# Will this change to a Trainium2 kernel pass its check?

The kernel runs 3 model parts in a row (internlm, longf, tinymoe) on the 8 cores of one Trainium2 chip. It is written with Tile and Bass and kept as a source tree under src/, which a build step joins into one file. The check builds it, runs it in the instruction-level simulator with the race detector on, and compares the outputs with a reference. The source before the change passes.

## The change

~~~diff
--- a/src/common/stream.py
+++ b/src/common/stream.py
@@ -1,17 +1,21 @@
-RING, SHORT = 16, 1024
+from math import prod
+RING, SHORT, BIG = 16, 1024, 2**15
 class Stream:
     def __init__(self, nc, tc):
         self.nc, self.ring = nc, [tc.alloc_semaphore(f"ring{n}") for n in range(RING)]
-        self.numbers, self.next, self.window = {}, 0, RING
+        self.numbers, self.next, self.window, self.big = {}, 0, RING, []
     def book(self, name, count):
         assert name not in self.numbers, name
         self.numbers[name] = range(self.next, self.next + count)
         self.next += count
         return self.numbers[name]
     def start(self, n, dst, src, cut=None):
-        for back in {RING, self.window}:
-            if n >= back:
-                self.nc.sync.wait_ge(self.ring[(n - back) % RING], 16 * ((n - back) // RING + 1))
+        if n >= RING:
+            self.there(self.nc.sync, n - RING)
+        if prod(dst.shape) >= BIG:
+            if self.window < RING and len(self.big) >= self.window:
+                self.there(self.nc.sync, self.big[-self.window])
+            self.big.append(n)
         self.nc.sync.dma_start(dst, src, max_dma_last_dim=cut).then_inc(self.ring[n % RING], 16)
     def load(self, name, *parts, cut=None):
         for n, (dst, src) in zip(self.book(name, len(parts)), parts):
@@ -21,6 +25,7 @@
             for part in range(len(self.numbers[name])):
                 self.wait_part(engine, name, part)
     def wait_part(self, engine, name, part):
-        n = self.numbers[name][part]
+        self.there(engine, self.numbers[name][part])
+    def there(self, engine, n):
         engine.wait_ge(self.ring[n % RING], 16 * (n // RING + 1))
 
--- a/src/order/attention.py
+++ b/src/order/attention.py
@@ -8,17 +8,12 @@
 def sp(k):
     plan.load(k)
     plan.load_output(k)
+    k.here = k.nc.sync.partition_id() == 0
     lplan.load_heads(k)
     mplan.load_small(k)
-    lplan.load_small(k)
     plan.load_rest(k)
-    k.stream.window = 2
+    k.stream.window = 3
     mplan.load_pieces(k, 0, 1)
-    lplan.load_output(k)
-    lplan.load_up(k)
-    lplan.load_down(k)
-    mplan.load_pieces(k, 1, 3)
-    k.here = k.nc.sync.partition_id() == 0
 def pe(k):
     warm.ones_pe(k, 8, 6)
     turn.pe(k, 0)
--- a/src/order/longf.py
+++ b/src/order/longf.py
@@ -5,7 +5,11 @@
 from src.tinymoe import gates
 from src.tinymoe import plan as mplan
 def sp(k):
-    mplan.load_pieces(k, 3, 4)
+    plan.load_output(k)
+    plan.load_small(k)
+    plan.load_up(k)
+    plan.load_down(k)
+    mplan.load_pieces(k, 1, 4)
 def pe(k):
     first.begin_pe(k, 1)
     first.early_pe(k)
--- a/src/order/mlp.py
+++ b/src/order/mlp.py
@@ -1,4 +1,4 @@
-from src.common import warm
+from src.common import stream, warm
 from src.internlm import deliver
 from src.internlm import output as first
 from src.longf import finish, mlp, output, parts, plan, scatter
@@ -7,7 +7,7 @@
 def sp(k):
     mplan.load_pieces(k, 4, 8)
     enter.sent_sp(k, (0, 1, 2))
-    k.stream.window = 16
+    k.stream.window = stream.RING
 def pe(k):
     first.late_pe(k)
     output.begin_pe(k)
~~~

## Review

The diff moves loads of longf from src/order/attention.py to src/order/longf.py and rewrites the wait in Stream.start. Where are stream, window, here and the load functions of the plans defined and called across src/?

~~~text
$ grep -rnE 'def load|load_[a-z]+\(|\.window|k\.here|stream\.|Stream\(' src
src/tinymoe/gates.py:6:    k.stream.wait(dve, "gates")
src/tinymoe/down.py:21:            k.stream.wait_part(pe, f"piece{j}", f)
src/tinymoe/experts.py:14:    parts = len(k.stream.numbers[f"piece{j}"])
src/tinymoe/experts.py:16:        k.stream.wait_part(pe, f"piece{j}", n)
src/tinymoe/plan.py:31:def load_small(k):
src/tinymoe/plan.py:32:    k.stream.load("gates", (k.t.gt, k.ins["tinymoe_gates"][:]))
src/tinymoe/plan.py:33:    k.stream.load("gm", (k.t.gm, k.ins["tinymoe_g_m"].rearrange("(p c) -> p c", c=CHUNKS)))
src/tinymoe/plan.py:42:def load_parts(k, j, lo, hi):
src/tinymoe/plan.py:47:        k.stream.book(name, len(parts))
src/tinymoe/plan.py:48:    for n, part in list(zip(k.stream.numbers[name], parts))[lo:hi]:
src/tinymoe/plan.py:49:        k.stream.start(n, *part, 2 * SHORT if 0 < j < 3 else SHORT if j < EARLY else None)
src/tinymoe/plan.py:50:def load_pieces(k, lo, hi):
src/tinymoe/plan.py:52:        load_parts(k, j, 0, CHUNKS)
src/tinymoe/enter.py:72:    k.stream.wait(dve, "gm")
src/main.py:32:    k.stream = stream.Stream(nc, tc)
src/main.py:48:                last = nc.sync.dma_start(*stores[n], cond=k.here)
src/internlm/turn.py:7:    k.stream.wait(pe, f"x{i}")
src/internlm/turn.py:18:        k.stream.wait(dve, "gain")
src/internlm/norm.py:9:    k.stream.wait(a, f"x{i}")
src/internlm/output.py:15:        k.stream.wait(pe, "xo", "wo_first")
src/internlm/output.py:18:        k.stream.wait(pe, "wo_rest")
src/internlm/project.py:14:                k.stream.wait_part(pe, w, c // 8)
src/internlm/project.py:23:        k.stream.wait(dve, "turn")
src/internlm/plan.py:19:def load(k):
src/internlm/plan.py:20:    t, ins, load = k.t, k.ins, k.stream.load
src/internlm/plan.py:27:    numbers = {w: k.stream.book(w, 2) for w in ("wk", "wv")}
src/internlm/plan.py:30:            k.stream.start(numbers[w][h], *half(getattr(t, w), "w_" + w[1], h))
src/internlm/plan.py:38:def load_output(k):
src/internlm/plan.py:40:    numbers = k.stream.book("xo", 4), k.stream.book("wo_first", 4)
src/internlm/plan.py:48:            k.stream.start(j, *part)
src/internlm/plan.py:49:def load_rest(k):
src/internlm/plan.py:50:    w, numbers = k.ins["internlm_w_o"].rearrange("(c p) n -> p c n", p=128), k.stream.book("wo_rest", 8)
src/internlm/plan.py:54:            k.stream.start(j, k.t.wo[:, c : c + 4, to + a : to + a + n // 2], w[:, c : c + 4, lo + a : lo + a + n // 2])
src/common/stream.py:5:        self.numbers, self.next, self.window = {}, 0, RING
src/common/stream.py:12:        for back in {RING, self.window}:
src/common/stream.py:16:    def load(self, name, *parts, cut=None):
src/order/experts.py:6:    plan.load_pieces(k, 8, 15)
src/order/longf.py:8:    mplan.load_pieces(k, 3, 4)
src/order/mlp.py:8:    mplan.load_pieces(k, 4, 8)
src/order/mlp.py:10:    k.stream.window = 16
(75 lines in all)
~~~

The grep placed Stream at src/main.py:32, the loads of pieces at src/tinymoe/plan.py:42-52 and a conditional store using k.here at src/main.py:48; longf's own definitions fell outside the printed lines. In which order does src/main.py run the order modules, and what else do its lines put on sync after the stream?

~~~text
$ cat -n src/main.py | sed -n '1,70p'
1	from contextlib import nullcontext
2	from types import SimpleNamespace
3	from src import schedule
4	from src.common import arena, consts, stream
5	from src.common.types import BF
6	from src.internlm import plan as internlm
7	from src.longf import plan as longf
8	from src.tinymoe import plan as tinymoe
9	EIGHT = ("core_a", "core_b", "hbm")
10	FOUR = ("core_b", "hbm")
11	def input_shard_spec():
12	    return {
13	        **{f"internlm_{n}": (None, EIGHT) for n in ("w_q", "w_k", "w_v")},
14	        **{f"longf_{n}": (None, FOUR) for n in ("w_q", "w_k", "w_v", "w_up")}, "longf_w_down": (FOUR, None),
15	        **{f"longf_{n}": (FOUR,) for n in ("b_q", "b_k", "b_v", "b_up")},
16	        **{f"tinymoe_{n}": (EIGHT, None, None) for n in ("w_gate", "w_up", "w_down")}, "tinymoe_gates": (None, EIGHT),
17	    }
18	def section(k, name, programs, begun, outputs):
19	    k.t.used.clear()
20	    done = {}
21	    with k.tc.tile_critical(name=name, done=done):
22	        if begun:
23	            k.nc.sync.nop().then_inc(begun, 1)
24	        for program in programs:
25	            program(k)
26	        if begun:
27	            done[begun, 1] = [k.every, *(k.t.tensors[n] for n in sorted(k.t.used - set(outputs)))]
28	        done.update({(sem, 1): [k.t.tensors[n]] for n, sem in outputs.items()})
29	def tile_stack_internlm_longf_tinymoe_kernel(tc, ins, outs):
30	    nc = tc.nc
31	    k = SimpleNamespace(nc=nc, tc=tc, ins=ins, outs=outs)
32	    k.stream = stream.Stream(nc, tc)
33	    k.t = arena.place(nc, {**consts.PLACES, **internlm.PLACES, **longf.PLACES, **tinymoe.PLACES})
34	    k.bank, k.bank16, k.every = arena.banks(nc)
35	    k.t.tensors |= {n: nc.dram_tensor(n + "_rows", list(out.shape), BF)[:] for n, out in zip(("y0", "y1"), outs)}
36	    sems = {n: tc.alloc_semaphore(n, fresh=True) for n in internlm.REMOTE + longf.REMOTE + tinymoe.REMOTE}
37	    sems |= {n: tc.alloc_semaphore(n) for n in internlm.LOCAL + longf.LOCAL + tinymoe.LOCAL + internlm.SENT + longf.SENT + tinymoe.SENT}
38	    sems |= {n: tc.alloc_semaphore(n) for n in schedule.SEMAPHORES}
39	    k.s = SimpleNamespace(**sems)
40	    first, rest = slice(0, 480), slice(480, 640)
41	    stores = {"y0 first": (outs[0][first], k.t.tensors["y0"][first]), "y0 rest": (outs[0][rest], k.t.tensors["y0"][rest])}
42	    stores |= {n: (out[:], k.t.tensors[n]) for n, out in zip(("y1", "y2"), outs[1:])}
43	    last = None
44	    for name, programs, begun, outputs, stored in schedule.SECTIONS:
45	        section(k, name, programs, begun and getattr(k.s, begun), {n: getattr(k.s, sem) for n, sem in outputs.items()})
46	        for n in stored:
47	            with tc.issue_after(last.ins) if last else nullcontext():
48	                last = nc.sync.dma_start(*stores[n], cond=k.here)
~~~

The lines show that section puts a sync nop incrementing begun ahead of its programs (lines 22-23), and conditional sync stores follow sections (lines 46-48); the module order comes from schedule.SECTIONS at line 44. Which sections exist, in which order are they listed, and which has a begun semaphore?

~~~text
$ cat -n src/schedule.py | sed -n '1,60p'
1	from src.order import attention, experts, longf, mlp
2	SECTIONS = (
3	    ("attention", attention.PROGRAMS, "go1", {}, ()),
4	    ("longf", longf.PROGRAMS, "go2", {}, ()),
5	    ("mlp", mlp.PROGRAMS, "go3", {}, ()),
6	    ("experts", experts.PROGRAMS, "go4", {"y2": "y2d"}, ()),
7	    ("arrival", experts.ARRIVAL, None, {"y0": "y0d"}, ("y0 first",)),
8	    ("last", experts.LAST, None, {"y1": "y1d"}, ("y0 rest", "y1", "y2")),
9	)
10	SEMAPHORES = ("go1", "go2", "go3", "go4", "y0d", "y1d", "y2d")
~~~

src/schedule.py:2-9 gives the section order: attention, longf, mlp, experts, arrival, last; src/main.py:33 places the tiles of tinymoe.PLACES. Where do the tiles that load_pieces fills lie, how many parts has each piece, and what waits stand ahead of a load in load_parts (src/tinymoe/plan.py:42)?

~~~text
$ cat -n src/tinymoe/plan.py | sed -n '1,56p'
1	from src.common.arena import LAST, R1, R2, R4, SLOTS
2	from src.common.stream import SHORT
3	from src.common.types import BF, F32
4	from src.internlm.config import TILES
5	from src.tinymoe.config import CHUNKS, PIECES
6	PLACES = {
7	    "h": (R1 + 41600, (128, 3, 12, 32), BF), "y2": (R2 + 28288, (96, 1536), BF), "part": (R2 + 3712, (128, 12, 96), BF),
8	    "sg": (R2 + 19072, (128, 2, 4, 96), F32), "hid3": (R2 + 12928, (128, 2, 4, 96), BF),
9	    "got": (R4, (128, 8, 96), BF), "goth": (R4 + 1536, (64, 8, 96), BF), "gm": (R4 + 6400, (128, 12), BF), "gt": (R4 + 6432, (96, 5), BF),
10	    "gtf": (R4 + 6464, (96, 5), F32), "gb": (R4 + 6496, (128, 5, 96), F32), "xn": (R4 + 8416, (128, 384), BF), "hown": (R4 + 9184, (64, 12, 32), BF), "hx": (R1 + 14464, (64, 3, 12, 32), BF),
11	    "tb": (R4 + 9952, (96, 192), BF), "onesf": (LAST, (64, 64), F32), "pickr": (LAST + 256, (64, 32), F32), "picked": (LAST + 384, (64, 12, 32), BF), "diag": (R2 + 19072, (96, 5, 96), BF),
12	    **{f"piece{j}": (SLOTS[j % len(SLOTS)], (128, 4, 1536) if kind == "down" else (128, 12, 512), BF) for j, (kind, _) in enumerate(PIECES)},
13	}
14	LOCAL = "gp gq rq xs hp hw hr hs mg mu sl sb hd dw yy pd pa sm su".split()
15	REMOTE = [*(f"x5r{r}" for r in range(3)), "x6r0", "x6r1", "x7r"]
16	SENT = ["x5s", "x6s", "x7s"]
17	EARLY = 8
18	def room(k, j):
19	    s = k.s
20	    if j == 0:
21	        return [(s.tx, 6), (s.sq, 9)]
22	    if j < 3:
23	        return [(s.tx, 2 * TILES), (s.sq, 3 * TILES), (s.acc, TILES)]
24	    if j == 3:
25	        return [(s.pv, 10)]
26	    if j < 7:
27	        return [(s.oo, 2)]
28	    if j < 10:
29	        return [(s.lo, 1), (s.up, 3), (s.dn, 2)][: j - 6]
30	    return [(s.mg, 1), (s.mu, 1), (s.mg, 2), (s.mu, 2), (s.dw, 1)][j - 10 : j - 9]
31	def load_small(k):
32	    k.stream.load("gates", (k.t.gt, k.ins["tinymoe_gates"][:]))
33	    k.stream.load("gm", (k.t.gm, k.ins["tinymoe_g_m"].rearrange("(p c) -> p c", c=CHUNKS)))
34	def parts_of(k, j):
35	    kind, e = PIECES[j]
36	    dst, src = getattr(k.t, f"piece{j}"), k.ins["tinymoe_w_" + kind][e]
37	    if kind == "down":
38	        src, step = src.rearrange("(f p) n -> p f n", p=128), 1
39	    else:
40	        src, step = src.rearrange("(p c) n -> p c n", c=CHUNKS), 2 if j < EARLY else 4
41	    return [(dst[:, c : c + step], src[:, c : c + step]) for c in range(0, dst.shape[1], step)]
42	def load_parts(k, j, lo, hi):
43	    name, parts = f"piece{j}", parts_of(k, j)
44	    if lo == 0:
45	        for sem, value in room(k, j):
46	            k.nc.sync.wait_ge(sem, value)
47	        k.stream.book(name, len(parts))
48	    for n, part in list(zip(k.stream.numbers[name], parts))[lo:hi]:
49	        k.stream.start(n, *part, 2 * SHORT if 0 < j < 3 else SHORT if j < EARLY else None)
50	def load_pieces(k, lo, hi):
51	    for j in range(lo, hi):
52	        load_parts(k, j, 0, CHUNKS)
~~~

The diff also moves longf's load_output, load_small, load_up and load_down, and src/main.py:7 names their module. Where do these longf tiles lie, and which waits guard their loads?

~~~text
$ cat -n src/longf/plan.py | sed -n '1,60p'
1	from src.common.arena import C, R2
2	from src.common.stream import SHORT
3	from src.common.types import BF, F32
4	from src.longf.config import B_3, B_K, B_Q, B_V, HALF
5	PLACES = {
6	    "q": (R2, (128, 2, 256), BF), "kk": (R2 + 1024, (128, 2, 384), BF), "vv": (R2 + 2560, (128, 3, 192), BF),
7	    "lx": (R2 + 3712, (128, 2, 2, 3, 128), BF), "lown": (R2 + 8320, (128, 2, 3, 64), BF), "lmix": (R2 + 9088, (64, 3, 256), BF),
8	    "mixo": (R2 + 10624, (128, 6, 64), BF), "tmp": (R2 + 11392, (128, 384), F32), "x1": (R2 + 12928, (128, 384), F32),
9	    "x1b": (R2 + 14464, (128, 384), BF), "x1T": (R2 + 15232, (128, 3, 2, 64), BF), "xg": (R2 + 16000, (128, 4, 3, 2, 64), BF), "hid": (R2 + 19072, (128, 6, 256), BF),
10	    "part2": (R2 + 22144, (128, 2, 768), BF), "w3": (R2 + 22144, (128, 6, 128), BF), "got2": (R2 + 28288, (128, 4, 384), BF), "x1l": (R2 + 31360, (128, 384), BF),
11	    "y1b": (R2 + 34432, (128, 384), BF), "rows": (R2 + 35200, (128, 1536), BF), "vec": (R2 + 38272, (128, 4, 384), BF),
12	    "bn": (R2 + 41408, (128, 6), F32), "mv": (R2 + 41440, (128, 2), F32),
13	    "ln": (R2 + 41472, (128, 8), F32),
14	    "wq2": (C, (128, 6, 192), BF), "wk2": (C + 2304, (128, 6, 192), BF), "wv2": (C + 4608, (128, 6, 192), BF), "wo2": (C + 6912, (128, 6, 768), BF),
15	    "wu": (C + 16128, (128, 6, 768), BF), "wd": (C + 25344, (128, 6, 768), BF),
16	}
17	LOCAL = "lk lq ld la xl wj lo st pr rs ct xb xf xt xv up ge dn dc dd zz yb".split()
18	REMOTE = [*(f"x2r{l}{b}" for l in range(2) for b in range(3)), "x2h", *(f"x{n}{r}" for n in ("3r", "4b") for r in range(4)), "x4r", "y1r"]
19	SENT = ["x2s", "x2hs", "x3s", "x4s", "x4bs", "y1s"]
20	def load_heads(k):
21	    by_chunk = lambda n: k.ins["longf_" + n].rearrange("(h p c) n -> p h c n", h=2, c=3)
22	    heads = [(dst.rearrange("p (h c) n -> p h c n", h=2), by_chunk(n)) for dst, n in ((k.t.wq2, "w_q"), (k.t.wk2, "w_k"), (k.t.wv2, "w_v"))]
23	    k.stream.load("heads", *heads)
24	    parts = ((B_V, "b_v", 0, 192), (B_Q, "b_q", 0, 192), (B_K, "b_k", 0, 128), (B_3 + 64, "b_k", 128, 192))
25	    k.stream.load("biases", *((k.t.rows[64:65, at : at + hi - lo], k.ins["longf_" + n][lo:hi].unsqueeze(0)) for at, n, lo, hi in parts))
26	def load_small(k):
27	    t, ins = k.t, k.ins
28	    row = lambda n, lo, hi: ins["longf_" + n][lo:hi].unsqueeze(0)
29	    half = lambda n, h: row(n, HALF * h, HALF * h + HALF).to_broadcast([64, HALF])
30	    k.stream.load("bo", (t.rows[0:1, 768:1536], row("b_o", 0, 768)))
31	    k.stream.load("vec", *((t.vec[64 * h : 64 * h + 64, j], half(n, h)) for j, n in enumerate(("g_a", "b_a", "g_m", "b_m")) for h in range(2)))
32	    k.stream.load("bup", (t.rows[0:1, 0:768], row("b_up", 0, 768)))
33	    k.stream.load("bdown", (t.rows[32:33, 0:768], row("b_down", 0, 768)))
34	def load_rows(k, name, dst, source):
35	    src = k.ins["longf_" + source].rearrange("(c p) n -> p c n", p=128)
36	    k.stream.load(name, *((dst[:, c], src[:, c]) for c in range(6)), cut=SHORT)
37	def load_output(k):
38	    load_rows(k, "wo2", k.t.wo2, "w_o")
39	def load_up(k):
40	    load_rows(k, "wu", k.t.wu, "w_up")
41	def load_down(k):
42	    load_rows(k, "wd", k.t.wd, "w_down")
~~~

Section order is attention, longf, mlp, experts, arrival, last; tinymoe room waits (src/tinymoe/plan.py:18-30) guard pieces besides the waits in Stream.start. Open hazards: a reader in attention that names a load not yet booked, a longf reader lacking its own wait, aliasing, a blocked sync. Which longf readers wait for which names?

~~~text
$ grep -rnE 'stream\.wait|numbers\[|t\.vec|t\.rows|t\.wo2|t\.wu|t\.wd' src/longf
src/longf/output.py:9:    k.stream.wait(pe, "bo", "wo2")
src/longf/output.py:14:        pe.matmul(y[h], t.ones[0:1, 0:64], t.rows[0:1, 768 + HALF * h : 768 + HALF * h + HALF], start=True, stop=False, skip_group_check=True)
src/longf/output.py:24:            last = pe.matmul(y[h], t.mixo[:, c], t.wo2[:, c, HALF * h : HALF * h + HALF], start=False, stop=c == CHUNKS - 1, skip_group_check=True)
src/longf/output.py:30:    k.stream.wait(dve, "vec")
src/longf/output.py:34:    layernorm.centre_dve(k, y, t.vec[:, 0])
src/longf/output.py:35:    layernorm.scale_dve(k, 0, 1, t.x1b, t.vec[:, 1]).then_inc(s.xb, 1)
src/longf/output.py:37:    layernorm.scale_dve(k, 0, 1, k.t.x1, k.t.vec[:, 1]).then_inc(k.s.xf, 1)
src/longf/mlp.py:29:        k.stream.wait(pe, "bup", "wu")
src/longf/mlp.py:34:        pe.matmul(acc[:, 256 * f : 256 * f + 256], t.rows[0:1, lo : lo + 128], ones, start=f == 0, stop=False, skip_group_check=True)
src/longf/mlp.py:39:        pairs = ((t.wu[:, c, lo : lo + 128], t.xg[:, :, c % 3, c // 3]) for c in range(CHUNKS))
src/longf/mlp.py:54:            k.stream.wait(pe, "bdown", "wd")
src/longf/mlp.py:58:            pe.matmul(y[:, lo:hi], t.quarter[32:33, :], t.rows[32:33, lo:hi], start=True, stop=False, skip_group_check=True)
src/longf/mlp.py:62:            last = pe.matmul(y[:, lo:hi], t.hid[:, f, 128 * tile : 128 * tile + 128], t.wd[:, f, lo:hi], start=False, stop=f == HIDDEN - 1, skip_group_check=True)
src/longf/project.py:8:    k.stream.wait(g, "heads")
src/longf/project.py:14:        k.stream.wait(pe, "heads", "biases")
src/longf/project.py:18:    ones, row = t.ones[64:65, :], lambda at, lo, hi: t.rows[64:65, at + lo : at + hi]
src/longf/plan.py:25:    k.stream.load("biases", *((k.t.rows[64:65, at : at + hi - lo], k.ins["longf_" + n][lo:hi].unsqueeze(0)) for at, n, lo, hi in parts))
src/longf/plan.py:30:    k.stream.load("bo", (t.rows[0:1, 768:1536], row("b_o", 0, 768)))
src/longf/plan.py:31:    k.stream.load("vec", *((t.vec[64 * h : 64 * h + 64, j], half(n, h)) for j, n in enumerate(("g_a", "b_a", "g_m", "b_m")) for h in range(2)))
src/longf/plan.py:32:    k.stream.load("bup", (t.rows[0:1, 0:768], row("b_up", 0, 768)))
src/longf/plan.py:33:    k.stream.load("bdown", (t.rows[32:33, 0:768], row("b_down", 0, 768)))
src/longf/plan.py:38:    load_rows(k, "wo2", k.t.wo2, "w_o")
src/longf/plan.py:40:    load_rows(k, "wu", k.t.wu, "w_up")
src/longf/plan.py:42:    load_rows(k, "wd", k.t.wd, "w_down")
src/longf/finish.py:13:    layernorm.centre_dve(k, summed(k), t.vec[:, 2])
src/longf/finish.py:14:    layernorm.scale_dve(k, 1, 2, t.y1b, t.vec[:, 3]).then_inc(s.yb, 1)
~~~

The longf placements use C and R2, and src/tinymoe/plan.py:1 takes LAST, R1, R2, R4 and SLOTS from src/common/arena.py. Which byte offsets do those names stand for, so that overlaps between late-loaded longf tiles and other tiles can be counted?

~~~text
$ cat -n src/common/arena.py | sed -n '1,50p'
1	from src.common.types import BF, F32
2	CONST = 16512
3	R1 = CONST + 3136
4	R2 = R1 + 43904
5	R4 = R2 + 41504
6	A = R4 + 10336
7	PIECE = 12288
8	B = A + 3 * PIECE
9	C = B + 37888
10	LAST = C + 3 * PIECE
11	assert LAST + 1152 <= 229344
12	SLOTS = [A, A + PIECE, A + 2 * PIECE, R1 + 1664, *(zone + n * PIECE for zone in (B, C) for n in range(3))]
13	BANKS = {
14	    0: "x transposed (chunks 0..7); scores of unit 8; internlm output, block 0; scores of longf units 12, 15; longf output, down and the sum of its parts; expert sum",
15	    1: "x transposed (chunks 8..15); q/k transposed of tiles 3, 4; scores of unit 8; weights of unit 9; internlm output, blocks 3..7 and tile 0; longf down; expert sum",
16	    2: "q/k/v, even tiles; scores of unit 9; internlm output, block 2; longf k of tile 1; weights of odd longf units; longf up; expert sum",
17	    3: "q/k/v, odd tiles; scores of unit 9; longf q/v of tile 1; mix of odd longf units; longf up; gate, even",
18	    4: "q/k transposed of tiles 0..2, weights of a unit transposed; x1 transposed; norms; up, even",
19	    5: "scores, even units; internlm output, block 1; longf k of tile 0; longf up; gate, odd; added slices",
20	    6: "scores, odd units; longf q/v of tile 0; y0 turned back; longf down; up, odd",
21	    7: "mix of a unit; gates of the expert layer ahead of longf's units; y0 of tile 0 turned back; longf down; rows of the expert layer (5 and 6 too); expert sum",
22	}
23	class Places:
24	    def __init__(self, tensors):
25	        self.tensors, self.used = tensors, set()
26	    def __getattr__(self, name):
27	        self.used.add(name)
28	        return self.tensors[name]
29	def place(nc, places):
30	    return Places({n: nc.alloc_sbuf_tensor_at(n, list(shape), dtype, offset=at)[:] for n, (at, shape, dtype) in places.items()})
31	def banks(nc):
32	    every = nc.alloc_psum_tensor("banks", [128, 8, 512], F32)
33	    return [every[:, b] for b in range(8)], [every[:, b].bitcast(BF) for b in range(8)], every[:]
~~~

src/main.py:6 and the first grep point to src/internlm/plan.py for the loads ahead of the moved ones. Where do the internlm tiles lie, and which loads precede load_rest on sync?

~~~text
$ cat -n src/internlm/plan.py | sed -n '1,56p'
1	from src.common.arena import A, B, R1, R4
2	from src.common.routes import IDS, rank
3	from src.common.types import BF, F32
4	from src.internlm.config import CHUNKS, FIRST, TILES, columns_of, tile_of
5	PLACES = {
6	    "gain": (R1, (128, 16), BF), "cs": (R1 + 32, (128, 2, 5, 64), BF), "ssq": (R1 + 1312, (128, 8), F32), "rms": (R1 + 1344, (128, 8), F32),
7	    "lnv": (R1 + 1376, (128, 8), F32), "stat": (R1 + 1408, (128, 16, 4), F32), "rot": (R1 + 1664, (128, 2, 4, 3, 64), F32),
8	    "qk": (R1 + 7808, (128, 2, 3, 128), BF), "qkT": (R1 + 9344, (128, 3, 640), BF), "v": (R1 + 13184, (128, 5, 128), BF), "hT": (R1 + 14464, (128, 2, 16, 128), BF),
9	    "p": (R1 + 22656, (128, 2, 640), BF), "pn": (R1 + 25216, (128, 2, 640), BF), "pT": (R1 + 27776, (128, 2, 640), BF),
10	    "mine": (R1 + 30336, (128, 5, 256), BF), "xo": (R1 + 32896, (128, 1024), BF), "xo0": (R1 + 34944, (32, 1024), BF),
11	    "yT": (R1 + 36992, (128, 8, 128), BF), "yT0": (R1 + 39040, (128, 8, 32), BF), "yn": (R1 + 39552, (128, 1024), BF), "yn0": (R1 + 30336, (32, 1024), BF),
12	    "junk": (R4, (128, 2048), BF),
13	    "x": (A, (128, 5, 2048), BF), "wq": (A + 20480, (128, 16, 256), BF), "wk": (A + 28672, (128, 16, 128), BF), "wv": (A + 32768, (128, 16, 128), BF),
14	    "wo": (B, (128, 16, 1024), BF), "mixT": (B + 32768, (128, 8, 2, 128), BF), "mixT0": (B + 36864, (128, 8, 2, 32), BF),
15	}
16	LOCAL = "idl con sq tx xe acc rp ra ve kt ke sc mx ex rc nm pt te pv me ob yb0 oo ys nt nv".split()
17	REMOTE = ["x1r0", "x1r1", "y0r"]
18	SENT = ["x1s", "x1s0", "y0s"]
19	def load(k):
20	    t, ins, load = k.t, k.ins, k.stream.load
21	    rows = lambda i: (t.x[:, i], ins["internlm_x"][128 * i : 128 * i + 128, :])
22	    by_chunk = lambda n: ins["internlm_" + n].rearrange("(p c) n -> p c n", c=CHUNKS)
23	    half = lambda dst, n, h: (dst[:, 8 * h : 8 * h + 8], by_chunk(n)[:, 8 * h : 8 * h + 8])
24	    by_tile = lambda n: ins["internlm_" + n].rearrange("(i p) e -> p i e", p=128)
25	    load("x0", rows(0))
26	    load("gain", (t.gain, ins["internlm_g_a"].rearrange("(p c) -> p c", c=CHUNKS)))
27	    numbers = {w: k.stream.book(w, 2) for w in ("wk", "wv")}
28	    for h in range(2):
29	        for w in ("wk", "wv"):
30	            k.stream.start(numbers[w][h], *half(getattr(t, w), "w_" + w[1], h))
31	        if h == 0:
32	            load("x1", rows(1))
33	    load("wq", half(t.wq, "w_q", 0), half(t.wq, "w_q", 1))
34	    load("x2", rows(2))
35	    load("turn", (t.cs[:, 0], by_tile("cos")), (t.cs[:, 1], by_tile("sin")))
36	    for i in range(3, TILES):
37	        load(f"x{i}", rows(i))
38	def load_output(k):
39	    t, x, w = k.t, k.ins["internlm_x"], k.ins["internlm_w_o"].rearrange("(c p) n -> p c n", p=128)
40	    numbers = k.stream.book("xo", 4), k.stream.book("wo_first", 4)
41	    for arm in k.nc.sync.switch_core_id(n=IDS):
42	        me = rank(arm)
43	        rows = [(t.xo, 128 * tile_of(me), 128), (t.xo0, FIRST * (tile_of(me) - 1), FIRST)]
44	        own = [(dst[:, to : to + n], x[r : r + m, lo : lo + n]) for dst, r, m in rows for lo, to, n in columns_of(me)]
45	        lo, to, n = columns_of(me)[0]
46	        first = [(t.wo[:, c : c + 4, to : to + n], w[:, c : c + 4, lo : lo + n]) for c in range(0, CHUNKS, 4)]
47	        for j, part in zip((*numbers[0], *numbers[1]), (*own, *first)):
48	            k.stream.start(j, *part)
49	def load_rest(k):
50	    w, numbers = k.ins["internlm_w_o"].rearrange("(c p) n -> p c n", p=128), k.stream.book("wo_rest", 8)
51	    for arm in k.nc.sync.switch_core_id(n=IDS):
52	        lo, to, n = columns_of(rank(arm))[1]
53	        for j, (c, a) in zip(numbers, ((c, a) for c in range(0, CHUNKS, 4) for a in (0, n // 2))):
54	            k.stream.start(j, k.t.wo[:, c : c + 4, to + a : to + a + n // 2], w[:, c : c + 4, lo + a : lo + a + n // 2])
~~~

Section order alone does not say what each order module imports or calls; the hunk in src/order/longf.py calls plan.load_output under an unprinted import. Which module does plan name there, and which programs does src/order/longf.py call?

~~~text
$ grep -rnE '^(from|import|def)|^    [a-z]|PROGRAMS' src/order/longf.py
1:from src.common import warm
2:from src.internlm import gather
3:from src.internlm import output as first
4:from src.longf import attend, handover, plan, project, scatter
5:from src.tinymoe import gates
6:from src.tinymoe import plan as mplan
7:def sp(k):
8:    mplan.load_pieces(k, 3, 4)
9:def pe(k):
10:    first.begin_pe(k, 1)
11:    first.early_pe(k)
12:    gates.pe(k)
13:    for n in range(2):
15:    warm.pe(k, 2, 0)
16:    for u in (10, 11, 12):
18:    attend.turn_pe(k, 10)
19:    first.block_pe(k, 1, 5, 0, 6)
20:    attend.turn_pe(k, 11)
21:    attend.mix_pe(k, 10)
22:    first.block_pe(k, 1, 5, 6, 12)
23:    attend.turn_pe(k, 12)
24:    attend.mix_pe(k, 11)
25:    first.block_pe(k, 1, 5, 12, 16)
26:    attend.mix_pe(k, 12)
27:    for u in (13, 14, 15):
29:    first.block_pe(k, 1, 6, 0, 4)
30:    attend.turn_pe(k, 13)
31:    first.block_pe(k, 1, 6, 4, 8)
32:    attend.turn_pe(k, 14)
33:    attend.mix_pe(k, 13)
34:    first.block_pe(k, 1, 6, 8, 12)
35:    attend.turn_pe(k, 15)
36:    attend.mix_pe(k, 14)
37:    attend.mix_pe(k, 15)
38:def act(k):
39:    for n in range(2):
41:    for step, u in zip("xxtxttxxtxtt", (10, 11, 10, 12, 11, 12, 13, 14, 13, 15, 14, 15)):
43:def dve(k):
44:    gates.dve(k)
45:    for n in range(2):
(48 lines in all)
~~~

For the moved loads, the printed longf waits name bo and wo2 (output.py:9), vec (output.py:30), bup and wu (mlp.py:29), bdown and wd (mlp.py:54), while finish.py:13-14 reads vec with no wait of its own printed; plan in src/order/longf.py is longf's, and C starts at B+37888, where mixT0 ends, clear of internlm. Still open: does any attention program in src/order/attention.py name those loads, and does anything use k.here early?

~~~text
$ cat -n src/order/attention.py | sed -n '1,80p'
1	from src.common import consts, warm
2	from src.internlm import attend, gather, heads, norm, output, plan, project, turn
3	from src.longf import handover
4	from src.longf import plan as lplan
5	from src.longf import project as lproject
6	from src.tinymoe import gates
7	from src.tinymoe import plan as mplan
8	def sp(k):
9	    plan.load(k)
10	    plan.load_output(k)
11	    lplan.load_heads(k)
12	    mplan.load_small(k)
13	    lplan.load_small(k)
14	    plan.load_rest(k)
15	    k.stream.window = 2
16	    mplan.load_pieces(k, 0, 1)
17	    lplan.load_output(k)
18	    lplan.load_up(k)
19	    lplan.load_down(k)
20	    mplan.load_pieces(k, 1, 3)
21	    k.here = k.nc.sync.partition_id() == 0
22	def pe(k):
23	    warm.ones_pe(k, 8, 6)
24	    turn.pe(k, 0)
25	    warm.ones_pe(k, 14, 6)
26	    project.pe(k, 0, 0, 8, ("wk", "wv"))
27	    warm.ones_pe(k, 3, 6)
28	    turn.pe(k, 1)
29	    warm.ones_pe(k, 4, 6)
30	    project.pe(k, 0, 8, 16, ("wk", "wv"))
31	    project.pe(k, 1, 0, 16, ("wk", "wv"))
32	    project.pe(k, 0, 0, 16, ("wq",))
33	    turn.pe(k, 2)
34	    project.pe(k, 1, 0, 16, ("wq",))
35	    for i in range(2, 5):
36	        u = 2 * (i - 2)
37	        project.pe(k, i, 0, 3)
38	        if u:
39	            attend.mix_pe(k, u - 1)
40	        heads.pe(k, i - 2)
41	        project.pe(k, i, 3, 8)
42	        attend.scores_pe(k, u)
43	        attend.scores_pe(k, u + 1)
44	        if i < 4:
45	            turn.pe(k, i + 1)
46	        project.pe(k, i, 8, 12)
47	        if i == 4:
48	            heads.pe(k, 3)
49	        attend.turn_pe(k, u)
50	        project.pe(k, i, 12, 16)
51	        attend.mix_pe(k, u)
52	        attend.turn_pe(k, u + 1)
53	    attend.scores_pe(k, 6)
54	    attend.scores_pe(k, 7)
55	    k.nc.tensor.wait_ge(k.s.ve, 4)
56	    warm.pe(k, 3, 3)
57	    attend.mix_pe(k, 5)
58	    heads.pe(k, 4)
59	    warm.pe(k, 4, 3)
60	    attend.turn_pe(k, 6)
61	    attend.scores_pe(k, 8)
62	    attend.scores_pe(k, 9)
63	    attend.mix_pe(k, 6)
64	    attend.turn_pe(k, 7)
65	    warm.pe(k, 2, 6)
66	    attend.mix_pe(k, 7)
67	    warm.pe(k, 2, 6)
68	    attend.turn_pe(k, 8)
69	    attend.turn_pe(k, 9)
70	    warm.pe(k, 2, 6)
71	    attend.mix_pe(k, 8)
72	    warm.pe(k, 2, 6)
73	    attend.mix_pe(k, 9)
74	    output.begin_pe(k, 0)
75	    for b in range(3):
76	        output.block_pe(k, 0, b)
77	def act(k):
78	    k.nc.scalar.preload_act_table_set("natural_log_exp_and_others")
79	    norm.act(k, 0)
80	    norm.act(k, 1)
~~~

The diff also moves k.nc.sync.partition_id ahead of load_rest, whose switch_core_id (src/internlm/plan.py:51) then branches after the value is made, and src/main.py:48 uses that value much later. Where do the libraries define partition_id and switch_core_id?

~~~text
$ grep -rnE 'def (partition_id|switch_core_id|alloc_register|free_register|snap|core_id)\b' lib/concourse
(library or docs, not printed)
~~~

Attention's printed part (lines 1-80) imports no longf output or mlp module, so its programs likely name none of the moved loads. The library grep pointed to switch_core_id at lib/concourse/bass.py:510 and 2170 and partition_id in the Rust stubs. Does switch_core_id branch in a way that can spoil a value made earlier on sync, as k.here now is?

~~~text
$ cat -n lib/concourse/bass.py | sed -n '2165,2240p'
(library or docs, not printed)
~~~

switch_core_id opens one body per physical core id, and each body branches to an end block; the lines show no write to other sync values, but register allocation itself was not read, so k.here stays open. The verdict takes up aliasing, the readers' waits, ring counts and the place of go2. Does the changed kernel pass the check?

## Verdict

1. The change moves longf's small, wo2, wu and wd loads and pieces 1 and 2 into the longf section, makes each large load wait, while the window is 3, for the third large load before it, and makes k.here before load_rest.
2. Ring counts: stream.py waited for n-16 and n-window; the n-16 wait stays, so two loads sharing a ring semaphore remain ordered. The wait on big[-3] names a load already started. Entries from several switch arms name the same numbers, which each core starts.
3. Readers: output.py:9 and 30 wait for bo, wo2 and vec; mlp.py:29 and 54 for bup, wu, bdown and wd. The printed longf readers do not need the old chain of window 2; finish.py:13 likely follows the vec wait on DVE.
4. Memory: C starts at B+37888, exactly at mixT0's end, B+36864+1024; rows and vec start at R2+35200 and R2+38272, past y2's end at R2+28288+3072. Pieces 1 to 3 keep their room waits (plan.py:20-25) and their order after piece 0.
5. Blocking: go2 (main.py:23) now precedes the piece 1 waits, so it comes earlier. Loads booked later could be named too soon, but attention.py imports neither longf output nor mlp; its lines past 80 were not read.
6. Open: k.here now lives across the switch in load_rest. It weighs most, since register allocation was not read, but the value is likely kept. Likely outcome: passes.

Forecast: passes.

## The check

~~~text
tile_stack_internlm_longf_tinymoe.py: 44 modules, 1680 lines
Relative error of output 0 in the simulator: 3.439e-03
Relative error of output 1 in the simulator: 5.693e-03
Relative error of output 2 in the simulator: 6.909e-03
1 passed
~~~

## What the pass rests on

The check answered that the changed kernel passes, with three relative errors below 0.7 percent. The ring wait on n - RING in stream.py is the wait that the change kept when it dropped the window wait for small loads. Where do the libraries name SemaphoreRace?

~~~text
$ grep -rnE 'SemaphoreRace|semaphore race' lib/concourse
(library or docs, not printed)
~~~

The grep pointed to the class at lib/concourse/race_detector.pyi:42 but showed no condition under which it is raised. Which exact lines now hold the ring wait, and does another line of start wait for load n - RING?

~~~text
$ cat -n src/common/stream.py | sed -n '1,32p'
1	from math import prod
2	RING, SHORT, BIG = 16, 1024, 2**15
3	class Stream:
4	    def __init__(self, nc, tc):
5	        self.nc, self.ring = nc, [tc.alloc_semaphore(f"ring{n}") for n in range(RING)]
6	        self.numbers, self.next, self.window, self.big = {}, 0, RING, []
7	    def book(self, name, count):
8	        assert name not in self.numbers, name
9	        self.numbers[name] = range(self.next, self.next + count)
10	        self.next += count
11	        return self.numbers[name]
12	    def start(self, n, dst, src, cut=None):
13	        if n >= RING:
14	            self.there(self.nc.sync, n - RING)
15	        if prod(dst.shape) >= BIG:
16	            if self.window < RING and len(self.big) >= self.window:
17	                self.there(self.nc.sync, self.big[-self.window])
18	            self.big.append(n)
19	        self.nc.sync.dma_start(dst, src, max_dma_last_dim=cut).then_inc(self.ring[n % RING], 16)
20	    def load(self, name, *parts, cut=None):
21	        for n, (dst, src) in zip(self.book(name, len(parts)), parts):
22	            self.start(n, dst, src, cut)
23	    def wait(self, engine, *names):
24	        for name in names:
25	            for part in range(len(self.numbers[name])):
26	                self.wait_part(engine, name, part)
27	    def wait_part(self, engine, name, part):
28	        self.there(engine, self.numbers[name][part])
29	    def there(self, engine, n):
30	        engine.wait_ge(self.ring[n % RING], 16 * (n // RING + 1))
~~~

The condition for SemaphoreRace is still not shown. Lines around lib/concourse/race_detector.pyi:42 may carry the detector's own description. What do they say of SemaphoreRace?

~~~text
$ cat -n lib/concourse/race_detector.pyi | sed -n '1,80p'
(library or docs, not printed)
~~~

The lines show the ring wait at stream.py:13-14; the wait at line 17 names a large load only and needs a window below 16, so small loads and those before the window have no second wait. The detector's stub names SemaphoreRace without its condition. Does the kernel fail once lines 13-14 are taken away?

Lines 13-14 of stream.py make sync wait for load n-16 before load n increments the same ring semaphore. The change keeps this wait as the one general limit after dropping the window wait for small loads. Without it two loads on one semaphore can be in flight together, and the increments of the later one can meet a wait meant for the earlier. The run should fail with a semaphore race on a ring semaphore.

~~~diff
--- a/src/common/stream.py
+++ b/src/common/stream.py
@@ -10,8 +10,6 @@
         self.next += count
         return self.numbers[name]
     def start(self, n, dst, src, cut=None):
-        if n >= RING:
-            self.there(self.nc.sync, n - RING)
         if prod(dst.shape) >= BIG:
             if self.window < RING and len(self.big) >= self.window:
                 self.there(self.nc.sync, self.big[-self.window])
~~~

The build likely succeeds and the simulator stops with SemaphoreRace on one of the ring semaphores, since two loads sixteen numbers apart increment it with no order between them.

~~~text
tile_stack_internlm_longf_tinymoe.py: 44 modules, 1678 lines
E   concourse.bass_interp.WorkerRaceCondition: Worker process crashed during simulation: 1 (exit code 1), 2 (exit code 1), 3 (exit code 1), 4 (exit code 1), 5 (exit code 1), 6 (exit code 1), 7 (exit code 1), 8 (exit code 1)
E   Worker 1 raised bass_rust.SemaphoreRace: SP (I-257) increments semaphore 101:ring0 from 16 to 32 and is not ordered after PE (I-6475)'s wait for it >= 16, which can be met by SP (I-203) (incremented it to 16) and also by this update: on hardware the wait may pass after either.
E   (The other workers' errors are in this exception's `raised`, and on stderr.)
1 failed
~~~

## Why

In src/common/stream.py each load n adds 16 to ring semaphore n % 16, and from load 16 on Stream.start first makes sync wait for load n-16 there. The changed kernel keeps this wait, confines the window wait to large loads, and passed. With lines 13-14 alone removed, it failed: worker 1 reported SemaphoreRace, SP's increment of ring0 from 16 to 32 not being ordered after PE's wait for 16, which either increment could meet. That run isolates the ring wait; the moved loads, the readers' own waits and the moved k.here were not tried apart. To carry away: reuse of the 16 ring semaphores held where each load from number 16 on waited for the load sixteen numbers earlier, and failed in the changed kernel without that wait.

Read before the verdict: src/main.py:1-70, src/schedule.py:1-60, src/tinymoe/plan.py:1-56, src/longf/plan.py:1-60, src/common/arena.py:1-50, src/internlm/plan.py:1-56, src/order/attention.py:1-80, lib/concourse/bass.py:2165-2240.
